# Will this change to a Trainium2 kernel pass its check?

The kernel runs 3 model parts in a row (falcon3, mt5d, qwen306) on the 8 cores of one Trainium2 chip. It is written with Tile and Bass and kept as a source tree under src/, which a build step joins into one file. The check builds it, runs it in the instruction-level simulator with the race detector on, and compares the outputs with a reference. The source before the change passes.

## The change

~~~diff
--- a/src/mt5d/cross.py
+++ b/src/mt5d/cross.py
@@ -1,6 +1,6 @@
 from src.common import norms, softmax
 from src.common.kernel import ACT, ALU, X, ds
-from src.mt5d import attention, memory, out
+from src.mt5d import attention, out
 from src.mt5d.config import DIM, GROUPS, HALVES, OWN, SCALE
 PARTS = (((0, 1), 0, 6), ((2, 3), 0, 6), ((4, 5), 0, 6), (tuple(range(6)), 6, 2))
 BANKS = (0, 1, 2, 7)
@@ -109,14 +109,11 @@
     read, factor = norms.power(k, p.small[:, R + 1:R + 2], k.bank[5][:, 0:1], DIM, sums(k, 1, k.bank[5], [late, factor]))
     k.P.wait(q_in, read, kept[2])
     ready.append(shifted(k, 2, reduced(k, 2, scores(k, 2)), factor))
-    values = memory.values(k, 6, 0, 4)
     own(k, kept)
     done = [exps(k, g, ready[g]) for g in range(3)]
     turn = lambda g: attention.turned(k, p.cp[g], p.cpT[g], [(g, 0, k.V, k.dve.tensor_copy)] + [(3 + g, 2, k.A, k.act.copy)] * (g == 2), done[g])
     weigh = lambda g: attention.weighed(k, g, p.cv, p.cpT[g], 640, turns[g])
-    turns = [turn(0)]
-    memory.take_values(k, 6, 0, 4, values, k.V, k.dve.tensor_copy)
-    turns.append(turn(1))
+    turns = [turn(0), turn(1)]
     k.P.wait(*p.cv_in)
     weighs = [weigh(0)]
     turns.append(turn(2))
--- a/src/mt5d/load.py
+++ b/src/mt5d/load.py
@@ -24,10 +24,9 @@
     for i, name in enumerate("qkv"):
         head_columns(k, name)
         beside(i)
+def cross_attention(k):
+    memory_columns(k, "ck")
+    memory_columns(k, "cv")
+    head_columns(k, "cq")
     plain(k, "wo", "w_o")
-def cross_attention(k):
-    memory(k)
-    memory_columns(k, "ck")
-    head_columns(k, "cq")
-    memory_columns(k, "cv")
 
--- a/src/schedule.py
+++ b/src/schedule.py
@@ -65,7 +65,9 @@
         down.first(k)
         down.product(k, (4, 5))
         m_load.self_attention(k, lambda i: load.down(k, 1, 4, ((0,), (1,), (2, 3))[i]))
-        load.down(k, 2, 4)
+        k.w.hold(p.bank_free[0], p.bank_free[1])
+        k.w.depth = 4
+        m_load.memory(k)
     down.send(k)
 def mt5d(k):
     p = k.m
@@ -84,16 +86,16 @@
         down.product(k, (9,))
     qkv.send_factors(k)
     with Section(k):
-        down.product(k, (7, 10))
+        memory.turn(k, range(5), (4, 5, 6, 7, 4))
     with Section(k):
         m_attention.run(k)
     mix = m_attention.send(k)
     with Section(k):
         qkv.gained(k, ("wcq",), "mt5d_g_c")
         cross.residual(k)
-        memory.turn(k, range(5), (3, 4, 5, 6, 3))
         memory.keys(k, (4, 5))
-        memory.take_values(k, 6, 4, 5, memory.values(k, 6, 4, 5), k.V, k.dve.tensor_copy)
+        memory.take_values(k, 6, 0, 4, memory.values(k, 6, 0, 4), k.A, k.act.copy)
+        memory.take_values(k, 3, 4, 5, memory.values(k, 3, 4, 5), k.V, k.dve.tensor_copy)
         reduce.copy(k)
         q_attention.zeros(k)
         q_qkv.gains(k)
@@ -107,44 +109,46 @@
         m_load.paired(k, "gate", "w_gate")
         m_load.paired(k, "up", "w_up")
         m_load.plain(k, "down", "w_down")
+        load.down(k, 2, 4)
         q_load.keys(k, 4, 8)
         k.w.hold(p.wo_free)
         q_load.front(k, "q")
         out.parts(k, "wco", (0, 1, 2, 5))
     out.send(k)
     with Section(k):
-        k.turner.run(k, 7, (4, 6, 7))
-        down.product(k, (11, 12))
+        k.turner.run(k, 6, (4, 6, 7))
+        down.product(k, (7, 10, 11))
     with Section(k):
         out.take(k, 5, p.x[:])
         p.norm.begin(p.x[:], "mt5d_g_m", p.x_in, p.h)
-        down.product(k, (13,), by_dve=True)
+        down.product(k, (12,), by_dve=True)
     qkv.send(k, p.h)
     with Section(k):
         k.w.hold(p.norm.factors(k.bank[6]))
         q_load.front(k, "kv")
         q_load.values(k, 0, 2)
         tables(k, GELU)
-        down.product(k, (14, 15))
+        down.product(k, (13, 14))
     qkv.send_factors(k)
     with Section(k):
-        k.turner.run(k, 6, (4, 5, 7))
-    with Section(k):
-        m_ffn.run(k)
+        k.turner.run(k, 7, (4, 5, 7))
+    with Section(k):
+        k.w.hold(m_ffn.run(k))
+        q_load.values(k, 2, 4)
     m_ffn.send_next(k)
     out.send(k)
 def qwen306(k):
     p = k.q
     with Section(k):
         tables(k, LN_EXP)
-        k.turner.run(k, 3, (4, 5, 6))
+        k.turner.run(k, 3, (0, 1, 2))
+        down.product(k, (15,))
     down.send_rest(k, 160, 368)
     with Section(k):
         q_qkv.take_x(k, 4)
         k.w.hold(p.x_arrived)
-        q_load.values(k, 2, 8)
+        q_load.values(k, 4, 8)
         q_load.rest(k)
-        q_load.plain(k, "down", "w_down")
         warm(k, 7, 4)
         q_qkv.run(k, 4, 5, 6, 3)
         warm(k, 7, 5)
@@ -155,6 +159,8 @@
         q_ffn.parts(k, p.wo, p.mix, 2, 2, p.part[0], p.mix_in, p.w_in["wo"])
     q_ffn.send(k, p.sum1, p.part[0])
     with Section(k):
+        k.w.hold_sent(p.part[0])
+        q_load.plain(k, "down", "w_down")
         reduce.rows(k, (5, 6), reduce.take(k, 1, y0))
         m_reduce.run(k, (3, 4))
     y0_in = reduce.send(k)
~~~

## Review

The change moves loads, memory turning and down products between sections of src/schedule.py. What does the schedule look like before the change, section by section, in its first 80 lines?

~~~text
$ cat -n src/schedule.py | sed -n '1,80p'
1	from src.common.consts import Consts
2	from src.common.exchange import Exchange
3	from src.common.kernel import Kernel
4	from src.common.lines import Section
5	from src.common.norms import Columns
6	from src.common.warm import warm
7	from src.falcon3 import attention, down, ffn, front, load, plan, reduce, wo
8	from src.mt5d import attention as m_attention, config as m_config, cross, ffn as m_ffn, load as m_load, memory, out, plan as m_plan, qkv, reduce as m_reduce
9	from src.qwen306 import attention as q_attention, cache, config as q_config, ffn as q_ffn, load as q_load, plan as q_plan, qkv as q_qkv
10	LN_EXP, SILU, GELU = "natural_log_exp_and_others", "silu_and_others", "gelu_apprx_tanh_and_others"
11	def tables(k, name):
12	    k.act.preload_act_table_set(name)
13	def falcon3(k):
14	    p = k.f
15	    with Section(k):
16	        tables(k, LN_EXP)
17	        k.w.depth = 6
18	        load.x(k)
19	        k.c.make(k)
20	        load.gain(k)
21	        load.turn_rows(k)
22	        k.c.load(k)
23	        k.rank = k.pool.partition_id()
24	        load.own_x(k)
25	        k.c.load_core(k)
26	        load.qkv(k)
27	        k.sp_rank = k.sp.partition_id()
28	        k.head = k.sp_rank % m_config.ACTIVE
29	        load.wo(k)
30	        load.gate_up(k, 0, "gate")
31	        k.c.make_rest(k)
32	        front.run(k)
33	    attention.send(k, 0)
34	    with Section(k):
35	        attention.second(k)
36	    attention.send(k, 1)
37	    with Section(k):
38	        k.c.turn_cols(k, k.bank[6])
39	        front.own_x(k)
40	        warm(k, 4, 11)
41	    for t in range(2):
42	        with Section(k):
43	            if t == 0:
44	                k.w.hold_sent(p.mix[1])
45	                load.gate_up(k, 0, "up", 0, 1)
46	            wo.run(k, t)
47	        wo.send(k, t)
48	    with Section(k):
49	        wo.squares(k)
50	        wo.residual(k)
51	        warm(k, 4, 14)
52	    wo.send_squares(k)
53	    wo.send_residual(k)
54	    with Section(k):
55	        k.w.hold_sent(p.x1g[1])
56	        k.w.depth = 4
57	        load.gate_up(k, 0, "up", 1, 2)
58	        load.gate_up(k, 1)
59	        ffn.start(k)
60	        for group in (2, 3):
61	            load.gate_up(k, group)
62	        load.down(k, 0, 4)
63	        k.w.depth = 6
64	        ffn.finish(k, lambda: tables(k, SILU))
65	        down.first(k)
66	        down.product(k, (4, 5))
67	        m_load.self_attention(k, lambda i: load.down(k, 1, 4, ((0,), (1,), (2, 3))[i]))
68	        load.down(k, 2, 4)
69	    down.send(k)
70	def mt5d(k):
71	    p = k.m
72	    with Section(k):
73	        qkv.gained(k, ("wq", "wk", "wv"), "mt5d_g_a")
74	        down.others(k, 6)
75	        down.product(k, (6,))
76	    with Section(k):
77	        tables(k, LN_EXP)
78	        p.norm.square(p.y0[:], reduce.add_up(k, 4))
79	        down.product(k, (8,), by_dve=True)
80	    qkv.send(k, p.y0)
~~~

Which sections of src/schedule.py follow line 80, up to line 159, and in which order do they stand in mt5d and qwen306?

~~~text
$ cat -n src/schedule.py | sed -n '80,159p'
80	    qkv.send(k, p.y0)
81	    with Section(k):
82	        k.w.hold(p.norm.factors(k.bank[5]))
83	        m_load.cross_attention(k)
84	        down.product(k, (9,))
85	    qkv.send_factors(k)
86	    with Section(k):
87	        down.product(k, (7, 10))
88	    with Section(k):
89	        m_attention.run(k)
90	    mix = m_attention.send(k)
91	    with Section(k):
92	        qkv.gained(k, ("wcq",), "mt5d_g_c")
93	        cross.residual(k)
94	        memory.turn(k, range(5), (3, 4, 5, 6, 3))
95	        memory.keys(k, (4, 5))
96	        memory.take_values(k, 6, 4, 5, memory.values(k, 6, 4, 5), k.V, k.dve.tensor_copy)
97	        reduce.copy(k)
98	        q_attention.zeros(k)
99	        q_qkv.gains(k)
100	    k.x.arrive(mix, block=True)
101	    down.send_rest(k, 0, 160)
102	    with Section(k):
103	        cross.run(k)
104	        k.w.hold(p.mix_arrived)
105	        m_load.head_rows(k, "co")
106	        q_load.keys(k, 0, 4)
107	        m_load.paired(k, "gate", "w_gate")
108	        m_load.paired(k, "up", "w_up")
109	        m_load.plain(k, "down", "w_down")
110	        q_load.keys(k, 4, 8)
111	        k.w.hold(p.wo_free)
112	        q_load.front(k, "q")
113	        out.parts(k, "wco", (0, 1, 2, 5))
114	    out.send(k)
115	    with Section(k):
116	        k.turner.run(k, 7, (4, 6, 7))
117	        down.product(k, (11, 12))
118	    with Section(k):
119	        out.take(k, 5, p.x[:])
120	        p.norm.begin(p.x[:], "mt5d_g_m", p.x_in, p.h)
121	        down.product(k, (13,), by_dve=True)
122	    qkv.send(k, p.h)
123	    with Section(k):
124	        k.w.hold(p.norm.factors(k.bank[6]))
125	        q_load.front(k, "kv")
126	        q_load.values(k, 0, 2)
127	        tables(k, GELU)
128	        down.product(k, (14, 15))
129	    qkv.send_factors(k)
130	    with Section(k):
131	        k.turner.run(k, 6, (4, 5, 7))
132	    with Section(k):
133	        m_ffn.run(k)
134	    m_ffn.send_next(k)
135	    out.send(k)
136	def qwen306(k):
137	    p = k.q
138	    with Section(k):
139	        tables(k, LN_EXP)
140	        k.turner.run(k, 3, (4, 5, 6))
141	    down.send_rest(k, 160, 368)
142	    with Section(k):
143	        q_qkv.take_x(k, 4)
144	        k.w.hold(p.x_arrived)
145	        q_load.values(k, 2, 8)
146	        q_load.rest(k)
147	        q_load.plain(k, "down", "w_down")
148	        warm(k, 7, 4)
149	        q_qkv.run(k, 4, 5, 6, 3)
150	        warm(k, 7, 5)
151	        q_attention.scores(k, 4, 5, 6)
152	        y0 = reduce.sums(k, 1)
153	        q_attention.turned(k, 4, 5, 6)
154	        q_attention.mixed(k, 4)
155	        q_ffn.parts(k, p.wo, p.mix, 2, 2, p.part[0], p.mix_in, p.w_in["wo"])
156	    q_ffn.send(k, p.sum1, p.part[0])
157	    with Section(k):
158	        reduce.rows(k, (5, 6), reduce.take(k, 1, y0))
159	        m_reduce.run(k, (3, 4))
~~~

Before the change load.down(k, 2, 4) stands at line 68 and memory.turn at line 94. What do the lines of falcon3 down products read, and how do they place banks and accumulate?

~~~text
$ cat -n src/falcon3/down.py | sed -n '1,80p'
1	from src.common.tokens import pairs
2	from src.falcon3.config import DOWN, MT5
3	def move(k, i, b, full, by_dve=False):
4	    p = k.f
5	    line, copy = (k.V, k.dve.tensor_copy) if i % 2 or by_dve else (k.A, k.act.copy)
6	    line.wait(full)
7	    for at, n in ((0, 24), (24, 8)) if i >= MT5 else ((0, 24),):
8	        src = b[:, 8 * at:8 * at + 8 * n].rearrange("p (s n) -> p s n", s=8)
9	        last = copy(p.part[1][:, :, 32 * (i - MT5) + at:32 * (i - MT5) + at + n] if i >= MT5 else p.part[0][:, :, 24 * i:24 * i + 24], src)
10	    p.bank_free[i % 4] = line.up(last)
11	def matmul(k, i, j):
12	    p, n = k.f, 256 if i >= MT5 else 192
13	    part = next(g for g in range(3) if i < DOWN[g + 1])
14	    k.P.wait(p.hid_in[j], p.down_in[part][j])
15	    return k.pe.matmul(k.bank[i % 4][:, 0:n], p.down[part][:, j, pairs(i - DOWN[part])], p.hid[:, j, 0:n], start=j == 0, stop=j == 7)
16	def others(k, bank):
17	    p, b = k.f, k.bank[bank]
18	    for i in range(MT5):
19	        for j in range(8):
20	            mm = k.pe.matmul(b[:, 64 * i:64 * i + 64], p.down[0][:, j, pairs(i)], p.hid[:, j, 192:256], start=i == 0 and j == 0, stop=j == 7,
21	                             skip_group_check=True)
22	    k.A.wait(k.P.up(mm))
23	    out = p.part[1][:, :, 320:368].rearrange("p s (i n) -> p s i n", i=MT5)
24	    k.A.up(k.act.copy(out, b[:, 0:384].rearrange("p (i s n) -> p s i n", i=MT5, s=8)))
25	def first(k):
26	    p = k.f
27	    k.P.wait(*(p.bank_free[i] for i in range(4)))
28	    for j in range(8):
29	        for i in range(4):
30	            mm = matmul(k, i, j)
31	            if j == 7:
32	                move(k, i, k.bank[i], k.P.up(mm))
33	def product(k, tiles, by_dve=False):
34	    p = k.f
35	    for i in tiles:
36	        k.P.wait(p.bank_free[i % 4])
37	        for j in range(8):
38	            mm = matmul(k, i, j)
39	        move(k, i, k.bank[i % 4], k.P.up(mm), by_dve)
40	def send(k):
41	    k.x.scatter(k.f.part_in[0][:], k.f.part[0][:], "R p S f -> S p R f")
42	def send_rest(k, lo, hi):
43	    k.x.scatter(k.f.part_in[1][:, :, lo:hi], k.f.part[1][:, :, lo:hi], "R p S f -> S p R f")
~~~

Which banks and tiles do memory.turn, memory.keys and memory.values use in src/mt5d/memory.py?

~~~text
$ cat -n src/mt5d/memory.py | sed -n '1,80p'
1	from src.common.arena import BF16
2	def turn(k, tiles, banks):
3	    p, c, free = k.m, k.c, {}
4	    k.P.wait(*p.w_in["mem"])
5	    for t, bank in zip(tiles, banks):
6	        b = k.bank[bank].bitcast(BF16)
7	        k.P.wait(free.get(bank))
8	        for j in range(6):
9	            full = k.pe.transpose(b[:, 128 * j:128 * j + 128], p.mem[:, t, j::6], c.ident[:])
10	        line, copy = (k.A, k.act.copy) if t % 2 else (k.V, k.dve.tensor_copy)
11	        line.wait(k.P.up(full))
12	        free[bank] = line.up(copy(p.memT[:, :, 128 * t:128 * t + 128], b[:, 0:768].rearrange("p (j n) -> p j n", j=6)))
13	        p.memT_in.append(free[bank])
14	def keys(k, banks):
15	    p = k.m
16	    k.P.wait(*p.memT_in, *p.w_in["wck"])
17	    for bank, lo, hi, line, copy in ((banks[0], 0, 512, k.V, k.dve.tensor_copy), (banks[1], 512, 640, k.A, k.act.copy)):
18	        b = k.bank[bank]
19	        for j in range(6):
20	            mm = k.pe.matmul(b[:, 0:hi - lo], p.wck[:, j, :], p.memT[:, j, lo:hi], start=j == 0, stop=j == 5)
21	        line.wait(k.P.up(mm))
22	        line.up(copy(p.ck[:, lo:hi], b[:, 0:hi - lo]))
23	def values(k, bank, lo, hi, at=0):
24	    p, b = k.m, k.bank[bank]
25	    k.P.wait(*p.memT_in, *p.w_in["wcv"])
26	    for t in range(lo, hi):
27	        c = at + 128 * (t - lo)
28	        for j in range(6):
29	            mm = k.pe.matmul(b[:, c:c + 128], p.memT[:, j, 128 * t:128 * t + 128], p.wcv[:, j, :], start=t == lo and j == 0, stop=j == 5,
30	                             skip_group_check=True)
31	    return k.P.up(mm)
32	def take_values(k, bank, lo, hi, full, line, copy):
33	    p = k.m
34	    line.wait(full)
35	    p.cv_in.append(line.up(copy(p.cv[:, lo:hi, :], k.bank[bank][:, 0:128 * (hi - lo)].rearrange("p (t n) -> p t n", n=128))))
~~~

Tile placement decides which bytes are shared. How does src/mt5d/plan.py place its tiles, the weights and memory tiles among them?

~~~text
$ cat -n src/mt5d/plan.py | sed -n '1,80p'
1	from src.common.arena import BF16, F32
2	from src.common.stages import F_DOWN, F_DOWN2, F_FFN, F_FFN2, F_FRONT, M_CO, M_CROSS, M_FFN, M_MID, M_OUT, M_QKV, M_SELF, Q_ATT, Q_QKV
3	from src.mt5d.config import KEYS
4	class Plan:
5	    def __init__(self, a):
6	        self.w_in = {}
7	        A = a.region("A", 24, 15)
8	        self.mem = A.take("m_mem", [128, 5, 768], BF16, (F_DOWN, M_CROSS))
9	        self.memT = A.take("m_memT", [128, 6, 640], BF16, (F_DOWN, M_CROSS))
10	        A = a.region("A")
11	        self.wo = A.take("m_wo", [128, 6, 768], BF16, (F_FFN, M_CROSS))
12	        self.xs = A.take("m_xs", [128, 6, 192], F32, (M_MID, M_CROSS))
13	        self.xsq = a.region("A", 45.75).take("m_xsq", [128, 6, 192], BF16, (M_MID, M_CROSS))
14	        self.xh = a.region("E", 8).take("m_xh", [128, 6, 192], BF16, (M_MID, M_CROSS))
15	        D = a.region("D")
16	        for n in ("wck", "wcv", "wq", "wk", "wv", "wcq"):
17	            setattr(self, n, D.take("m_" + n, [128, 6, 128], BF16, (F_FRONT, M_CROSS)))
18	        self.wco = D.take("m_wco", [128, 768], BF16, (F_FRONT, M_CO))
19	        self.ck = D.take("m_ck", [128, 640], BF16, (F_FRONT, M_CROSS))
20	        self.cv = D.take("m_cv", [128, 5, 128], BF16, (F_FRONT, M_CROSS))
21	        B = a.region("B0")
22	        self.gate = B.take("m_gate", [128, 6, 256], BF16, (F_FFN2, M_FFN))
23	        self.up = B.take("m_up", [128, 6, 256], BF16, (F_FFN2, M_FFN))
24	        self.down = B.take("m_down", [128, 2, 768], BF16, (F_FFN2, M_FFN))
25	        self.h_all = B.take("m_h_all", [128, 8, 144], BF16, (M_QKV, M_FFN))
26	        self.r_all = B.take("m_r_all", [128, 8, 24], F32, (M_QKV, M_FFN))
27	        self.mix_all = B.take("m_mix_all", [128, 8, 192], BF16, (M_SELF, M_CROSS))
28	        self.part_in = B.take("m_part_in", [128, 8, 144], BF16, (M_SELF, Q_ATT))
29	        self.next_in = B.take("m_next_in", [128, 8, 96], BF16, (M_FFN, Q_QKV))
30	        self.part = B.take("m_part", [128, 8, 6, 24], BF16, (M_SELF, Q_ATT))
31	        self.next = B.take("m_next", [128, 6, 16], BF16, (M_FFN, Q_ATT))
32	        self.hid = B.take("m_hid", [128, 2, 192], BF16, (M_FFN, M_FFN))
33	        self.l_g, self.l_act = B.take("m_l_g", [128, 64], F32, (M_FFN, M_FFN)), B.take("m_l_act", [128, 32], F32, (M_FFN, M_FFN))
34	        self.l_hid = B.take("m_l_hid", [128, 2, 16], BF16, (M_FFN, M_FFN))
35	        self.g = [B.take(f"m_g{i}", [128, 2, 192], F32, (M_FFN, M_FFN)) for i in range(2)]
36	        self.act = [B.take(f"m_act{i}", [128, 192], F32, (M_FFN, M_FFN)) for i in range(2)]
37	        self.y1T = B.take("m_y1T", [128, 6, 24], BF16, (M_OUT, Q_ATT))
38	        self.y1r = B.take("m_y1r", [24, 768], BF16, (M_OUT, Q_ATT))
39	        S = a.region("S", 4, 4)
40	        live = (F_DOWN2, Q_ATT)
41	        self.y0 = S.take("m_y0", [128, 6, 24], BF16, live)
42	        self.x = S.take("m_x", [128, 6, 24], F32, live)
43	        self.h = S.take("m_h", [128, 6, 24], BF16, live)
44	        self.sq = S.take("m_sq", [128, 6, 24], BF16, live)
45	        self.r = S.take("m_r", [128, 24], F32, live)
46	        self.small = S.take("m_small", [128, 16], F32, live)
47	        self.qk = S.take("m_qk", [128, 2, 192], BF16, live)
48	        self.mix = S.take("m_mix", [128, 192], BF16, live)
49	        self.inv = S.take("m_inv", [128, 192], F32, live)
50	        self.memT_in, self.cv_in = [], []
51	        S = a.region("S", 13, 8)
52	        self.vT = S.take("m_vT", [128, 192], BF16, (M_QKV, M_SELF))
53	        self.v = S.take("m_v", [128, 2, 128], BF16, (M_QKV, M_SELF))
54	        self.p = [S.take(f"m_p{g}", [128, n], BF16, (M_SELF, M_SELF)) for g, n in enumerate(KEYS)]
55	        self.pT = [S.take(f"m_pT{g}", [128, -(-n // 128), 128], BF16, (M_SELF, M_SELF)) for g, n in enumerate(KEYS)]
56	        S = a.region("S", 13, 8)
57	        self.cp = [S.take(f"m_cp{g}", [128, 640], BF16, (M_CROSS, M_CROSS)) for g in range(3)]
58	        self.cpT = [S.take(f"m_cpT{g}", [128, 5, 128], BF16, (M_CROSS, M_CROSS)) for g in range(3)]
~~~

mem lies at region A offset 24, live F_DOWN to M_CROSS, and wo in region A from its start. Open hazards are wo against shared bytes and down[2] loaded later. The second side of the sharing hazard is falcon3. Where does src/falcon3/plan.py place down, hid, gate and up, and until which stage?

~~~text
$ cat -n src/falcon3/plan.py | sed -n '1,75p'
1	from src.common.arena import BF16, F32
2	from src.falcon3.config import DOWN
3	from src.common.stages import F_ATT, F_DOWN, F_FFN, F_FFN2, F_FRONT, F_WO, F_WO2, M_CO, M_FFN, M_MID, M_OUT, M_QKV, M_SELF, Q_FFN, Q_OUT
4	EARLY = (F_FRONT, F_FRONT)
5	class Plan:
6	    def __init__(self, a):
7	        self.ffn_in = {}
8	        A = a.region("A")
9	        self.x_rows = A.take("f_x_rows", [128, 2, 2048], BF16, EARLY)
10	        self.xT = A.take("f_xT", [128, 16, 256], BF16, EARLY)
11	        self.wq, self.wk, self.wv = (A.take(f"f_w{n}", [128, 16, 256], BF16, EARLY) for n in "qkv")
12	        self.wo = A.take("f_wo", [128, 16, 256], BF16, (F_FRONT, F_WO2))
13	        B = a.region("B0"), a.region("B1")
14	        self.gate, self.up = ([r.take(f"f_{n}{g}", [128, 4, 1024], BF16, (F_FRONT, F_FFN)) for g in range(4)] for r, n in zip(B, ("gate", "up")))
15	        C = a.region("C")
16	        self.down_in = [[], [], []]
17	        self.down = [C.take(f"f_down{i}", [128, 8, 128 * (DOWN[i + 1] - DOWN[i])], BF16, (F_FFN, M_CO)) for i in range(3)]
18	        self.x_gained = a.region("C").take("f_x_gained", [128, 2, 256], F32, (F_FRONT, F_WO2))
19	        E = a.region("E")
20	        self.mix_all = [E.take(f"f_mix_all{t}", [128, 8, 256], BF16, (F_ATT, F_WO2)) for t in range(2)]
21	        self.x1_all = [E.take(f"f_x1_all{t}", [128, 8, 256], BF16, (F_WO, F_FFN2)) for t in range(2)]
22	        self.x1_own = E.take("f_x1_own", [128, 8, 64], BF16, (F_WO2, Q_FFN))
23	        self.ssq_all = E.take("f_ssq_all", [8, 256], F32, (F_WO, F_FFN))
24	        self.part_in = [a.region(r, at).take(f"f_part_in{i}", [128, 8, n], BF16, live) for i, (r, at, n, live) in enumerate((
25	            ("E", 0, 144, (F_DOWN, M_QKV)), ("A", 40, 368, (M_CO, Q_FFN))))]
26	        self.part = [a.region("E", 8 + 2.25 * i).take(f"f_part{i}", [128, 8, n], BF16, (F_DOWN, last)) for i, (n, last) in enumerate((
27	            (144, M_SELF), (368, Q_FFN)))]
28	        self.junk = a.region("E", 8).take("f_junk", [128, 2048], BF16, EARLY)
29	        S = a.region("S", 0, 8)
30	        self.q, self.k, self.v = (S.take(f"f_{n}", [128, 2, 256], BF16, (F_FRONT, F_ATT)) for n in "qkv")
31	        self.mix = [S.take(f"f_mix{t}", [128, 256], BF16, (F_ATT, F_WO2)) for t in range(2)]
32	        self.x_ownT = S.take("f_x_ownT", [128, 2, 256], BF16, (F_FRONT, F_WO2))
33	        self.rbc = S.take("f_rbc", [128, 256], F32, (F_FRONT, F_FFN2))
34	        self.small = S.take("f_small", [128, 16], F32, (F_FRONT, F_FFN))
35	        F = a.region("S", 8, 9)
36	        self.t1, self.t2 = (F.take(f"f_t{i}", [128, 2, 256], F32, EARLY) for i in (1, 2))
37	        self.tables = F.take("f_tables", [128, 2, 256], F32, EARLY)
38	        self.cos_rows, self.sin_rows = (F.take(f"f_{n}_rows", [128, 2, 128], BF16, EARLY) for n in ("cos", "sin"))
39	        self.diag = F.take("f_diag", [128, 2, 128], F32, EARLY)
40	        self.gain, self.gain_raw = F.take("f_gain", [128, 16], F32, EARLY), F.take("f_gain_raw", [128, 16], BF16, EARLY)
41	        W = a.region("S", 8, 8)
42	        self.x1f = [W.take(f"f_x1f{t}", [128, 2, 128], F32, (F_WO, F_FFN)) for t in range(2)]
43	        self.x1g = [W.take(f"f_x1g{t}", [128, 256], BF16, (F_WO, F_FFN)) for t in range(2)]
44	        self.sq = [W.take(f"f_sq{t}", [128, 256], BF16, (F_WO, F_WO2)) for t in range(2)]
45	        self.x1b = W.take("f_x1b", [128, 8, 64], BF16, (F_WO, F_FFN))
46	        self.ssq = W.take("f_ssq", [1, 256], F32, (F_WO, F_FFN))
47	        self.diag2 = W.take("f_diag2", [128, 2, 128], F32, (F_WO, F_FFN))
48	        T = a.region("S", 17, 4)
49	        self.p = [T.take(f"f_p{t}", [128, 256], BF16, (F_ATT, F_ATT)) for t in range(2)]
50	        self.pT = [T.take(f"f_pT{t}", [128, 2, 128], BF16, (F_ATT, F_ATT)) for t in range(2)]
51	        self.plain = a.region("S", 20).take("f_plain", [128, 2, 256], BF16, EARLY)
52	        self.x_own = a.region("S", 19).take("f_x_own", [128, 2, 256], BF16, (F_FRONT, F_ATT))
53	        self.hid = a.region("S", 0).take("f_hid", [128, 8, 256], BF16, (F_FFN, M_CO))
54	        self.act = [a.region("S", 4 + 3 * t).take(f"f_act{t}", [128, 256], F32, (F_FFN, F_FFN2)) for t in range(2)]
55	        self.glu = [a.region("S", 16 + 2 * t).take(f"f_glu{t}", [128, 2, 256], F32, (F_FFN, F_FFN2)) for t in range(2)]
56	        Y = a.region("S", 8, 5)
57	        self.y0T = Y.take("f_y0T", [128, 16, 32], BF16, (F_DOWN, Q_OUT))
58	        self.y0r = Y.take("f_y0r", [32, 2048], BF16, (M_OUT, Q_OUT))
~~~

Cross attention changes its values and banks. What do the lines of src/mt5d/cross.py use for banks and orders?

~~~text
$ cat -n src/mt5d/cross.py | sed -n '1,79p'
1	from src.common import norms, softmax
2	from src.common.kernel import ACT, ALU, X, ds
3	from src.mt5d import attention, memory, out
4	from src.mt5d.config import DIM, GROUPS, HALVES, OWN, SCALE
5	PARTS = (((0, 1), 0, 6), ((2, 3), 0, 6), ((4, 5), 0, 6), (tuple(range(6)), 6, 2))
6	BANKS = (0, 1, 2, 7)
7	R, MINUS = 12, 14
8	def part(i):
9	    tiles, core, n = PARTS[i]
10	    return slice(tiles[0], tiles[-1] + 1), slice(24 * core, 24 * core + 24 * n)
11	def residual(k):
12	    for (tiles, core, n), bank in zip(PARTS, BANKS):
13	        for i in tiles:
14	            at = 24 * n * (i - tiles[0])
15	            mm = k.pe.matmul(k.bank[bank][:, at:at + 24 * n].rearrange("p (r n) -> p r n", r=n), k.c.ident[:],
16	                             k.m.h_all[:, core:core + n, 24 * i:24 * i + 24], start=i == tiles[0], stop=False, skip_group_check=True)
17	    k.P.up(mm)
18	def product_of(k, i):
19	    tiles, _, n = PARTS[i]
20	    return k.bank[BANKS[i]][:, 0:24 * n * len(tiles)].rearrange("p (i n) -> p i n", n=24 * n)
21	def stream(k, i, full):
22	    k.A.wait(full)
23	    return k.A.up(k.act.copy(k.m.xh[(slice(None), *part(i))], product_of(k, i)))
24	def keep(k, i, after):
25	    k.V.wait(after)
26	    return k.V.up(k.dve.tensor_copy(k.m.xs[(slice(None), *part(i))], product_of(k, i)))
27	def squares(k, i, h_in):
28	    at = (slice(None), *part(i))
29	    k.A.wait(h_in)
30	    return k.A.up(k.act.activation(k.m.xsq[at], k.m.xh[at], ACT.Square))
31	def own(k, after):
32	    k.G.wait(*after)
33	    k.m.x_in = k.G.up(k.pool.tensor_copy(k.m.x[:], k.m.xs[:, :, ds(k.rank * OWN, OWN)]))
34	def q(k, t, bank, tiles):
35	    p = k.m
36	    lo, n = HALVES[t]
37	    for j in tiles:
38	        mm = k.pe.matmul(bank[:, 0:n], p.wcq[:, j, :], p.xh[:, j, lo:lo + n], start=j == 0, stop=j == 5)
39	    return mm
40	def sums(k, t, bank, after):
41	    p = k.m
42	    lo, n = HALVES[t]
43	    k.P.wait(*after)
44	    for row in range(0, 128, n):
45	        for j in range(6):
46	            mm = k.pe.matmul(bank[row:row + n, 0:1], p.xsq[:, j, lo:lo + n], k.c.ones[:, 0:1], start=j == 0, stop=j == 5)
47	    return k.P.up(mm)
48	def scores(k, g):
49	    p = k.m
50	    for head, token, n, row in GROUPS[g]:
51	        half = slice(64 * head, 64 * head + 64)
52	        for bank, lo, hi in ((g, 0, 512), (3 + g, 512, 640)):
53	            mm = k.pe.matmul(k.bank[bank][row:row + n, 0:hi - lo], p.qk[half, 0, token:token + n], p.ck[half, lo:hi], start=True, stop=True)
54	    return k.P.up(mm)
55	def reduced(k, g, full):
56	    p = k.m
57	    k.V.wait(full)
58	    k.dve.reduce_max(p.small[:, g:g + 1], k.bank[g][:], X)
59	    return k.V.up(k.dve.reduce_max(p.small[:, 3 + g:4 + g], k.bank[3 + g][:, 0:128], X))
60	def shifted(k, g, last, factor):
61	    p = k.m
62	    m, m2, r, minus = (p.small[:, i:i + 1] for i in (g, 3 + g, R + g // 2, MINUS + g // 2))
63	    if g != 1:
64	        k.V.wait(factor)
65	        last = k.V.up(k.dve.tensor_scalar(minus, r, -1.0, None, ALU.mult))
66	    k.V.wait(last)
67	    return k.V.up(k.dve.scalar_tensor_tensor(m, m, m2, minus, ALU.max, ALU.mult))
68	def exps(k, g, ready):
69	    p = k.m
70	    m, scale = (p.small[:, i:i + 1] for i in (g, R + g // 2))
71	    softmax.exps(k, p.cp[g][:, 0:512], k.bank[g][:], m, scale, ready)
72	    return softmax.exps(k, p.cp[g][:, 512:640], k.bank[3 + g][:, 0:128], m, scale, ready)
73	def run(k):
74	    p = k.m
75	    mix, w = p.mix_all, p.wo
76	    product = lambda i, tiles, n: out.product(k, out.side_by_side(k.bank[BANKS[i]], n, PARTS[i][0][0]), w, mix, tiles, 24 * PARTS[i][1], n, first=False)
77	    k.P.wait(*p.w_in["wo"], *p.w_in["wcq"])
78	    full = [k.P.up(product(u, PARTS[u][0], 144)) for u in range(3)]
79	    p.mix_arrived = full[0]
~~~

cross.residual, called before cross.run, opens banks 0, 1, 2, 7 at lines 11-17; new values use 6 and 3, apart from these. mem and wo lie apart in region A. Which lines of src/ read turner, memT_in, cv_in, down_in, constants and the w_in marks?

~~~text
$ grep -rnE 'turner|cv_in|memT_in|down_in|constants|w_in\[|DOWN =|MT5 =' src
src/schedule.py:116:        k.turner.run(k, 7, (4, 6, 7))
src/schedule.py:131:        k.turner.run(k, 6, (4, 5, 7))
src/schedule.py:140:        k.turner.run(k, 3, (4, 5, 6))
src/schedule.py:155:        q_ffn.parts(k, p.wo, p.mix, 2, 2, p.part[0], p.mix_in, p.w_in["wo"])
src/schedule.py:171:        q_ffn.parts(k, p.down, p.hid, 3, 2, p.part[1], hid, p.w_in["down"])
src/schedule.py:189:    k.turner = cache.Turner(k)
src/qwen306/attention.py:49:        k.P.wait(p.w_in["v_past"][i // 2])
src/qwen306/ffn.py:19:    k.P.wait(p.norm.ready, *p.w_in["gate"], *p.w_in["up"])
src/qwen306/cache.py:11:            k.P.wait(free.get(bank), p.w_in["k_rows"][b // 2])
src/qwen306/load.py:4:    k.q.w_in[name] = [k.w.load(dst, dst[:].rearrange("p (c m) n -> p c (m n)", m=2), src)]
src/qwen306/load.py:7:    k.q.w_in[name] = [k.w.load(dst, dst[:], k.ins["qwen306_" + source].rearrange("(k p) n -> p k n", p=128))]
src/qwen306/qkv.py:21:    k.P.wait(p.norm.ready, *p.w_in["wq"], *p.w_in["wk"], *p.w_in["wv"])
src/common/arena.py:16:        self.taken, self.constants = [], set()
src/common/lines.py:59:        if not (found and name in self.k.arena.constants):
src/common/consts.py:33:        k.arena.constants |= {t.name for t in vars(self).values() if hasattr(t, "name")}
src/mt5d/cross.py:77:    k.P.wait(*p.w_in["wo"], *p.w_in["wcq"])
src/mt5d/cross.py:120:    k.P.wait(*p.cv_in)
src/mt5d/plan.py:50:        self.memT_in, self.cv_in = [], []
src/mt5d/memory.py:4:    k.P.wait(*p.w_in["mem"])
src/mt5d/memory.py:13:        p.memT_in.append(free[bank])
src/mt5d/memory.py:16:    k.P.wait(*p.memT_in, *p.w_in["wck"])
src/mt5d/memory.py:25:    k.P.wait(*p.memT_in, *p.w_in["wcv"])
src/mt5d/memory.py:35:    p.cv_in.append(line.up(copy(p.cv[:, lo:hi, :], k.bank[bank][:, 0:128 * (hi - lo)].rearrange("p (t n) -> p t n", n=128))))
src/mt5d/ffn.py:15:    k.P.wait(*p.w_in["gate"], *p.w_in["up"])
src/mt5d/ffn.py:27:    k.P.wait(hid, *p.w_in["down"])
src/mt5d/load.py:4:    k.m.w_in[name] = [k.w.load(dst, dst[:], k.ins["mt5d_" + source].rearrange("(k p) n -> p k n", p=128))]
src/mt5d/load.py:8:    k.m.w_in[name] = [k.w.load(dst, dst[:].rearrange("p (c m) n -> p c (m n)", m=2), src)]
src/mt5d/load.py:12:    k.m.w_in["w" + name] = [k.w.load(dst, dst[:, m::2, :], src[m]) for m in range(2)]
src/mt5d/load.py:15:    k.m.w_in["w" + name] = [k.w.load(dst, dst[:], k.ins["mt5d_w_" + name][ds(k.head * 128, 128), :])]
src/mt5d/load.py:18:    p.w_in["mem"] = [k.w.load(p.mem, p.mem[:], k.ins["mt5d_mem"].rearrange("(p t) d -> p t d", t=5))]
src/mt5d/load.py:22:    k.m.w_in["w" + name] = [k.w.load(dst, dst[:], src)]
src/mt5d/qkv.py:8:        k.V.wait(*p.w_in[n])
src/mt5d/qkv.py:9:        p.w_in[n] = [k.V.up(k.dve.tensor_tensor(split, split, k.c.col(gain).unsqueeze(3).to_broadcast([128, 3, 2, 128]), ALU.mult))]
src/mt5d/qkv.py:26:    k.P.wait(*p.w_in["wq"], *p.w_in["wk"], *p.w_in["wv"])
src/mt5d/out.py:15:    k.P.wait(p.mix_in, *p.w_in[name])
src/falcon3/down.py:14:    k.P.wait(p.hid_in[j], p.down_in[part][j])
src/falcon3/config.py:5:MT5 = 6
src/falcon3/config.py:6:DOWN = (0, 6, 12, 16)
src/falcon3/front.py:70:    k.P.wait(p.w_in[name][h])
src/falcon3/front.py:79:    k.P.wait(p.w_in["v"][h], p.plain_in, p.rbc_in[0])
(43 lines in all)
~~~

The lines show that product writes tile i at columns 32 * (i - 6), so tiles 7 and 10 fill columns 32-64 and 128-160, which line 101 of src/schedule.py sends before the moved products. Where does lib/concourse treat reads of unwritten or stale memory?

~~~text
$ grep -rnE '[Uu]ninit|unwritten|never written|[Ss]tale|poison|read.before.writ' lib/concourse
(library or docs, not printed)
~~~

What does scatter in src/common/exchange.py read at send time, and does it wait for later products?

~~~text
$ cat -n src/common/exchange.py | sed -n '1,80p'
1	from concourse import mybir
2	from concourse.libnrt import ArmIdentity, get_dma_mask_from_physical
3	ARMS = 128
4	def core_of(arm, rank):
5	    first = int(arm) - int(arm) % 8
6	    chip = [ArmIdentity(first + q, n=ARMS) for q in range(8)]
7	    return next(a.pa for a in chip if a.logical % 8 == rank)
8	def route(arm, source, target):
9	    return get_dma_mask_from_physical(core_of(arm, source).phys, core_of(arm, target).phys)
10	class Exchange:
11	    def __init__(self, k, sems, shared):
12	        self.tc = k.tc
13	        self.block = k.tc.collective(replica_groups=[list(range(8))], sems=sems, shared_outs=shared)
14	        self.cc = self.block.__enter__()
15	        self.free = list(self.cc.sems)
16	    def send(self, dst, src, late, **pattern):
17	        sem = self.free.pop(0)
18	        arrival = sem, self.cc.remote_dma_broadcast_einops(dst, src, remote_sem=sem, **pattern), dst
19	        if late:
20	            return arrival
21	        self.arrive(arrival)
22	    def arrive(self, arrival, block=False):
23	        sem, inc, dst = arrival
24	        self.cc.wait_inc(sem, inc, acquire=[dst], block_collective=block)
25	    def gather(self, dst, src, pattern, late=False):
26	        return self.send(dst, src, late, repeat=pattern)
27	    def scatter(self, dst, src, pattern):
28	        self.send(dst, src, False, rearrange=pattern)
29	    def to_first(self, dst, slot, src):
30	        sem = self.free.pop(0)
31	        for arm in self.tc.SwitchCoreId([mybir.EngineType.Pool], n=ARMS):
32	            rank, target = arm.logical % 8, core_of(arm, 0)
33	            self.cc.remote_dma(slot(rank), src, remote_sem=sem, pid=target.pnc, routing_id=target.rid,
34	                               dma_engine_mask=route(arm, rank, 0))
35	        return sem, dst
36	    def first_has(self, *arrivals):
37	        for arm in self.tc.SwitchCoreId([mybir.EngineType.Pool], n=ARMS):
38	            if arm.logical % 8 == 0:
39	                for sem, dst in arrivals:
40	                    self.cc.wait_inc(sem, sum(route(arm, r, 0).bit_count() for r in range(8)), acquire=[dst])
41	    def close(self):
42	        self.block.__exit__(None, None, None)
~~~

Other writers of part[1] of falcon3 could fill these columns. Which lines of src/ name part[1], part_in or send_rest?

~~~text
$ grep -rnE 'part\[1\]|part_in|send_rest|down\.product|\.part\b' src
src/schedule.py:66:        down.product(k, (4, 5))
src/schedule.py:75:        down.product(k, (6,))
src/schedule.py:79:        down.product(k, (8,), by_dve=True)
src/schedule.py:84:        down.product(k, (9,))
src/schedule.py:87:        down.product(k, (7, 10))
src/schedule.py:101:    down.send_rest(k, 0, 160)
src/schedule.py:117:        down.product(k, (11, 12))
src/schedule.py:121:        down.product(k, (13,), by_dve=True)
src/schedule.py:128:        down.product(k, (14, 15))
src/schedule.py:141:    down.send_rest(k, 160, 368)
src/schedule.py:155:        q_ffn.parts(k, p.wo, p.mix, 2, 2, p.part[0], p.mix_in, p.w_in["wo"])
src/schedule.py:156:    q_ffn.send(k, p.sum1, p.part[0])
src/schedule.py:171:        q_ffn.parts(k, p.down, p.hid, 3, 2, p.part[1], hid, p.w_in["down"])
src/schedule.py:173:    sum2_in = k.x.to_first(p.sum2[:], lambda r: p.sum2[:, r, :], p.part[1][:])
src/schedule.py:190:    into = (*f.mix_all, *f.x1_all, f.ssq_all, f.x1_own, *f.part_in, m.h_all, m.r_all, m.mix_all, m.part_in, m.next_in, q.sum1, q.sum2)
src/qwen306/plan.py:41:        self.part = [E.take(f"q_part{i}", [128, 128], BF16, live) for i in range(2)]
src/mt5d/reduce.py:7:    k.V.wait(added(k, b[:, 0:144], lambda s: p.part_in[:, s, :]))
src/mt5d/plan.py:28:        self.part_in = B.take("m_part_in", [128, 8, 144], BF16, (M_SELF, Q_ATT))
src/mt5d/plan.py:30:        self.part = B.take("m_part", [128, 8, 6, 24], BF16, (M_SELF, Q_ATT))
src/mt5d/ffn.py:50:            part = copy(p.part[:, :, 2 * u + i, :], b[:, 192 * i:192 * i + 192].rearrange("p (s n) -> p s n", s=8))
src/mt5d/out.py:22:            out, src = p.part[:, :, i, :], k.bank[bank][:, 192 * (i % 2):192 * (i % 2) + 192].rearrange("p (s n) -> p s n", s=8)
src/mt5d/out.py:29:    k.x.scatter(k.m.part_in[:], k.m.part[:].rearrange("p s i n -> p s (i n)"), "R p S f -> S p R f")
src/mt5d/out.py:32:    k.V.wait(added(k, k.bank[bank][:, 0:144], lambda s: p.part_in[:, s, :]))
src/falcon3/down.py:9:        last = copy(p.part[1][:, :, 32 * (i - MT5) + at:32 * (i - MT5) + at + n] if i >= MT5 else p.part[0][:, :, 24 * i:24 * i + 24], src)
src/falcon3/down.py:23:    out = p.part[1][:, :, 320:368].rearrange("p s (i n) -> p s i n", i=MT5)
src/falcon3/down.py:41:    k.x.scatter(k.f.part_in[0][:], k.f.part[0][:], "R p S f -> S p R f")
src/falcon3/down.py:42:def send_rest(k, lo, hi):
src/falcon3/down.py:43:    k.x.scatter(k.f.part_in[1][:, :, lo:hi], k.f.part[1][:, :, lo:hi], "R p S f -> S p R f")
src/falcon3/reduce.py:6:    k.V.wait(added(k, b[:, 0:144], lambda s: p.part_in[0][:, s, :], x1(k)[:, 0:MT5, 0:24]))
src/falcon3/reduce.py:12:    added(k, b[:, 0:320], lambda s: p.part_in[1][:, s, 0:320], x1(k)[:, MT5:OUT, :])
src/falcon3/reduce.py:13:    return added(k, b[:, 320:368], lambda s: p.part_in[1][:, s, 320:368], x1(k)[:, 0:MT5, 24:32], first=False)
src/falcon3/plan.py:24:        self.part_in = [a.region(r, at).take(f"f_part_in{i}", [128, 8, n], BF16, live) for i, (r, at, n, live) in enumerate((
src/falcon3/plan.py:26:        self.part = [a.region("E", 8 + 2.25 * i).take(f"f_part{i}", [128, 8, n], BF16, (F_DOWN, last)) for i, (n, last) in enumerate((
~~~

Exchange.send takes the bytes at its place, and the grep shows no other writer of columns 32-64 and 128-160. lib/concourse/timeline_sim.py line 176 names a check of uninitialized reads. Which lines say how reads of uninitialized memory, or of another tensor's, are judged?

~~~text
$ grep -rnE 'check_uninitialized_reads|uninitialized|another tensor|other tensor' lib/concourse
(library or docs, not printed)
~~~

In lib/concourse, bass_interp_rust.pyi lines 453-465 say: unwritten bytes, or bytes that are another tensor's, raise by default. Tiles 7 and 10 are sent at line 101 before they are computed. Does the simulator stop at that send as a bad read?

## Verdict

1. The change moves weight loads, memory.turn and values, and down.product of tiles 7 and 10. That product stood at line 87 of src/schedule.py; it now follows out.send at line 114.
2. down.py line 9 writes tile i to columns 32 * (i - 6) of f_part1, so tile 7 fills 32-64 and tile 10 fills 128-160. Line 101, send_rest(k, 0, 160), stays unchanged and sends both ranges. Program order guarded this before; now both products follow the send. exchange.py lines 16-21 issue the send in place. The other writer of f_part1, down.py lines 23-24, fills 320-368.
3. f_part1 starts at E + 10.25 KiB, where f_x1_all tiles lay until F_FFN2. The stub of the simulator's shadow memory says that, by default, a read raises when its bytes were never written or were last written through another tensor.
4. Moved wo (A 0-9 KiB) and mem (A 24-31.5 KiB) lie apart. cross.residual opens banks 0, 1, 2, 7; the new values use 6 and 3. These are closed.
5. DOWN is (0, 6, 12, 16), so tiles 7, 10, 11 need part 1 and 12-15 part 2, loaded before line 113. Tile 15 uses bank 3, beside turner banks 0, 1, 2, and falls in the later send of 160-368. These are closed.
6. The send of columns 32-64 and 128-160 weighs most and likely fires as a bad read.

Forecast: bad read.

## The check

~~~text
tile_stack_falcon3_mt5d_qwen306.py: 41 modules, 1879 lines
E   concourse.bass_interp.WorkerFailure: Worker process crashed during simulation: 2 (exit code 1), 3 (exit code 1), 4 (exit code 1), 5 (exit code 1), 6 (exit code 1)
E   Worker 2 raised RuntimeError: Attempt to read data for sbuf tensor timed_kernel/f_part1_135 (id: 48) accessed memory that's potentially conflicting with
E     - timed_kernel/f_x1_all0_128 (debug: Some(OpDebugInfo(OpDebugInfoData { op_name: None, tensorizer_id: None, filename: Some("tile_stack_falcon3_mt5d_qwen306.py"), lineno: Some(29), bass_funcname: Some("common_arena__Arena.place"), kernel_name: Some("test_tile_stack_falcon3_mt5d_qwen306:timed_kernel"), 
E    [len(self.mem_ids) = 200]
E   caused by RuntimeError: in instruction I-2020: OpDebugInfo(OpDebugInfoData { op_name: None, tensorizer_id: None, filename: Some("tile_stack_falcon3_mt5d_qwen306.py"), lineno: Some(308), bass_funcname: Some("common_exchange__Exchange.send"), kernel_name: Some("test_tile_stack_falcon3_mt5d_qwen306:timed_kernel"), 
E   (The other workers' errors are in this exception's `raised`, and on stderr.)
1 failed
~~~

## Finding the cause

The output confirms a bad read: f_part1 is read in Exchange.send over bytes last written through f_x1_all0. The patch restores tiles 7 and 10 before send_rest(k, 0, 160) and keeps the moved loads and the memory.turn. Do the remaining moves pass the check?

The message names a read of f_part1 in Exchange.send that meets bytes of f_x1_all0. In src/schedule.py the change replaces down.product(k, (7, 10)), which stood before attention, by memory.turn, and adds tiles 7 and 10 to the product behind out.send. send_rest(k, 0, 160) still stands before cross.run. By src/falcon3/down.py line 9, tiles 7 and 10 write columns 32-64 and 128-160 of f_part1, and these ranges are sent before their products run. Some of these bytes lie in the place of f_x1_all0, an earlier tenant of region E, and still hold what was written through it. The product of both tiles goes back into the section of memory.turn: it uses banks 3 and 2, while memory.turn uses banks 4 to 7.

~~~diff
--- a/src/schedule.py
+++ b/src/schedule.py
@@ -87,6 +87,7 @@
     qkv.send_factors(k)
     with Section(k):
         memory.turn(k, range(5), (4, 5, 6, 7, 4))
+        down.product(k, (7, 10))
     with Section(k):
         m_attention.run(k)
     mix = m_attention.send(k)
@@ -117,7 +118,7 @@
     out.send(k)
     with Section(k):
         k.turner.run(k, 6, (4, 6, 7))
-        down.product(k, (7, 10, 11))
+        down.product(k, (11,))
     with Section(k):
         out.take(k, 5, p.x[:])
         p.norm.begin(p.x[:], "mt5d_g_m", p.x_in, p.h)
~~~

The check likely passes: tiles 6 to 10 are written before the send of columns 0-160, and tiles 11 to 15 before the send of 160-368. The remaining risk is the order around hold_sent on q_part0.

~~~text
tile_stack_falcon3_mt5d_qwen306.py: 41 modules, 1880 lines
Relative error of output 0 in the simulator: 4.505e-03
Relative error of output 1 in the simulator: 7.315e-03
Relative error of output 2 in the simulator: 7.254e-03
1 passed
~~~

The fix was run again with one part left out at a time (lines of the changed kernel):
- src/schedule.py:90: needed; without it: E   concourse.bass_interp.WorkerFailure: Worker process crashed during simulation: 1 (exit code 1), 4 (exit code 1), 5 (exit code 1), 6 (exit code 1), 7 (exit code 1), 8 (exit code 1)
- src/schedule.py:120: not needed, the check passes without it.

What is left of the fix, which passes:

~~~diff
--- a/src/schedule.py
+++ b/src/schedule.py
@@ -87,6 +87,7 @@
     qkv.send_factors(k)
     with Section(k):
         memory.turn(k, range(5), (4, 5, 6, 7, 4))
+        down.product(k, (7, 10))
     with Section(k):
         m_attention.run(k)
     mix = m_attention.send(k)
~~~

## Why

The change moved down.product of tiles 7 and 10 in src/schedule.py behind out.send, while send_rest(k, 0, 160) stayed before cross.run. By line 9 of src/falcon3/down.py these tiles fill columns 32-64 and 128-160 of f_part1, so the send read both ranges before their products. The failed run names a read of f_part1 in Exchange.send and its conflict with f_x1_all0, an earlier tenant of region E. With down.product(k, (7, 10)) in the section of memory.turn the check passed, even with the later product left in place. The runs do not separate tile 7 from tile 10.

In these runs, sending columns 0-160 of f_part1 failed when tiles 7 and 10 were first computed after it, and held when tiles 6 to 10 were computed before it.

Read before the verdict: src/schedule.py:1-80, src/schedule.py:80-159, src/falcon3/down.py:1-80, src/mt5d/memory.py:1-80, src/mt5d/plan.py:1-80, src/falcon3/plan.py:1-75, src/mt5d/cross.py:1-79, src/common/exchange.py:1-80.
